# Will this change to a Trainium2 kernel pass its check?

The kernel runs 3 model parts in a row (retnet, hunyuan, clip) on the 8 cores of one Trainium2 chip. It is written with Tile and Bass and kept as a source tree under src/, which a build step joins into one file. The check builds it, runs it in the instruction-level simulator with the race detector on, and compares the outputs with a reference. The source before the change passes.

## The change

~~~diff
--- a/src/hunyuan/loads.py
+++ b/src/hunyuan/loads.py
@@ -13,10 +13,10 @@
     heads.append((L.hrows[4:20, :], ins["b_cq"].rearrange("(h e) -> h e", e=E)))
     b01 = [(L.b01[:, i, :], ins["b_mod"][i * D:(i + 1) * D].rearrange("(p t) -> p t", t=KT)) for i in range(2)]
     return [
-        Load("cond", [(L.cond[:], ins["cond"][:, :])], [L.cond[:]], "early"),
-        Load("b01", b01, [L.b01[:]], "early"),
-        Load("bqkv", spread, [L.bqkv[:]], "early"),
-        Load("bqkv", heads, [L.hrows[:]], "early"),
+        Load("cond", [(L.cond[:], ins["cond"][:, :])], [L.cond[:]]),
+        Load("b01", b01, [L.b01[:]]),
+        Load("bqkv", spread, [L.bqkv[:]]),
+        Load("bqkv", heads, [L.hrows[:]]),
     ]
 def plan_wmod(L, key, c0, n, area, pieces=1):
     m = n // pieces
@@ -35,7 +35,8 @@
     L.wqkv = [Tiled(L.ins[n], standing("wqkv", L.areas["w_qkv"]), inner=KT) for n in ("w_q", "w_k", "w_v")]
     return [load for w in L.wqkv for load in w.loads("w_qkv")]
 def prefetch(L):
-    L.stream.load("hunyuan", early_vectors(L) + plan_mod01(L) + plan_wqkv(L))
+    cond, *vectors = early_vectors(L)
+    L.stream.load("hunyuan", [cond, *plan_mod01(L), *plan_wqkv(L), *vectors])
 def plan_text(L):
     L.memx = L.tile("memx", [128, 2, D_TXT], BF)
     L.wckv = L.tile("wckv", [128, 2, 8, SL], BF)
--- a/src/retnet/plan.py
+++ b/src/retnet/plan.py
@@ -13,5 +13,5 @@
 qk5 gate4 M4 rope5 O0 v5 V5 X0 O1 s5 fade5 g5 G5 X1
 """
 ORDER_LAST_MIX = "pv5 ln5 o2 gate5 r2 T5"
-ORDER_FFN = "O3 X2 U0 X3 O4 H0", "U1 X4 O5 t1 X5 h1", "U2 U3 H2 U4 H3 U5 H4 D0 H5 Y0 D1 Y1 D2 Y2", "D3 Y3", "D4 Y4"
+ORDER_FFN = "O3 X2 U0 X3", "O4 H0 U1 X4", "O5 t1 X5 h1", "U2 U3 H2 U4 H3 U5 H4 D0 H5 Y0 D1 Y1 D2 Y2", "D3 Y3", "D4 Y4"
 
--- a/src/schedule.py
+++ b/src/schedule.py
@@ -31,16 +31,17 @@
     retnet.open_ffn(r, [h.m01], ["m01"])
     retnet.feed_forward(r, 0)
     silu_cond(h)
+    retnet.feed_forward(r, 1)
     share_mod01(h, r.ffn_block)
-    retnet.feed_forward(r, 1)
+    retnet.feed_forward(r, 2)
     retnet.open_rows(r)
-    retnet.feed_forward(r, 2)
+    retnet.feed_forward(r, 3)
     natural_log(h)
     hunyuan.prepare(h)
     h.x = [rows(r.rows[b][:]) for b in sorted(r.rows)]
-    retnet.feed_forward(r, 3)
+    retnet.feed_forward(r, 4)
     finish_mod01(h)
-    retnet.feed_forward(r, 4)
+    retnet.feed_forward(r, 5)
     ln_stats(h, 0)
     ln_apply(h, 0)
     retnet.last_rows(r)
~~~

## Review

The diff reorders loads in prefetch, drops the "early" argument from four Load entries, and moves share_mod01 behind a new second piece of feed_forward. This look at src/hunyuan/loads.py asks what plan_mod01 is, and which areas the reordered loads name.

~~~text
$ cat -n src/hunyuan/loads.py | sed -n '1,60p'
1	from src.common.names import BF
2	from src.common.stream import Gate, Load
3	from src.common.weights import Tiled, as_rows, on_every, row_of, standing
4	from src.hunyuan.config import D, D_TXT, E, KT, SL
5	def early_vectors(L):
6	    ins = L.ins
7	    L.cond = L.tile("cond", [1, SL], BF)
8	    L.b01 = L.tile("b01", [128, 2, KT], BF)
9	    L.bqkv = L.tile("bqkv", [128, 3 * SL], BF)
10	    L.hrows = L.tile("hrows", [20, E], BF)
11	    spread = [on_every(L.bqkv[:, i * SL:(i + 1) * SL], ins[n]) for i, n in enumerate(("b_q", "b_k", "b_v"))]
12	    heads = [(L.hrows[i:i + 1, :], row_of(ins[n])) for i, n in enumerate(("g_qn", "g_kn", "g_cqn", "g_ckn"))]
13	    heads.append((L.hrows[4:20, :], ins["b_cq"].rearrange("(h e) -> h e", e=E)))
14	    b01 = [(L.b01[:, i, :], ins["b_mod"][i * D:(i + 1) * D].rearrange("(p t) -> p t", t=KT)) for i in range(2)]
15	    return [
16	        Load("cond", [(L.cond[:], ins["cond"][:, :])], [L.cond[:]], "early"),
17	        Load("b01", b01, [L.b01[:]], "early"),
18	        Load("bqkv", spread, [L.bqkv[:]], "early"),
19	        Load("bqkv", heads, [L.hrows[:]], "early"),
20	    ]
21	def plan_wmod(L, key, c0, n, area, pieces=1):
22	    m = n // pieces
23	    src, out, plan, late = L.ins["w_mod"], [], [], []
24	    for i in range(pieces):
25	        wa, wb = (area.tile(n, [rows, m], BF) for n, rows in (("wma", 128), ("wmb", 48)))
26	        cols = slice(c0 + i * m, c0 + i * m + m)
27	        plan.append(Load(f"{key}{i}", [(wa[:], src[0:128, cols])], [wa[:]]))
28	        late.append(Load(f"{key}b", [(wb[:], src[128:176, cols])], [wb[:]]))
29	        out.append((wa, wb))
30	    return out, plan + late
31	def plan_mod01(L):
32	    L.wm01, plan = plan_wmod(L, "mod01_", 0, 22 * 128, L.areas["w_mod01"], pieces=2)
33	    return plan
34	def plan_wqkv(L):
35	    L.wqkv = [Tiled(L.ins[n], standing("wqkv", L.areas["w_qkv"]), inner=KT) for n in ("w_q", "w_k", "w_v")]
36	    return [load for w in L.wqkv for load in w.loads("w_qkv")]
37	def prefetch(L):
38	    L.stream.load("hunyuan", early_vectors(L) + plan_mod01(L) + plan_wqkv(L))
39	def plan_text(L):
40	    L.memx = L.tile("memx", [128, 2, D_TXT], BF)
41	    L.wckv = L.tile("wckv", [128, 2, 8, SL], BF)
42	    weights = [(L.wckv[:, i, :, :], L.ins[n].rearrange("(p t) n -> p t n", t=8)) for i, n in enumerate(("w_ck", "w_cv"))]
43	    return [
44	        Load("text", [(L.memx[:], L.ins["mem"].rearrange("(t p) n -> p t n", p=128))], [L.memx[:]]),
45	        Load("text", weights, [L.wckv[:]]),
46	    ]
47	def late_vectors(L, key):
48	    ins = L.ins
49	    L.vrows = L.tile("vrows", [83, 128], BF)
50	    at, L.vcol, rows = 0, {}, []
51	    for name, lo in (("b_mod", 2 * D), ("b_o", 0), ("b_co", 0), ("b_down", 0), ("b_up", 0)):
52	        n = ins[name].shape[0] // 128 - lo // 128
53	        rows.append(as_rows(L.vrows, at, ins[name][lo:lo + 128 * n]))
54	        L.vcol[name] = at
55	        at += n
56	    L.bckv = L.tile("bckv", [128, 2 * SL], BF)
57	    spread = [on_every(L.bckv[:, i * SL:(i + 1) * SL], ins[n]) for i, n in enumerate(("b_ck", "b_cv"))]
58	    return [Load(key, rows, [L.vrows[:]]), Load(key, spread, [L.bckv[:]])]
59	def load_rest(L):
60	    L.wm2, plan_m2 = plan_wmod(L, "mod2_", 22 * 128, 11 * 128, L.areas["w_mod2"])
~~~

The lines show prefetch giving L.stream.load one list of entries, with "early" as the fourth field of four entries. This look at src/common/stream.py asks what the fourth field selects, which queue issues each load, and what semaphore or gate each load uses.

~~~text
$ cat -n src/common/stream.py | sed -n '1,75p'
1	from contextlib import contextmanager
2	from dataclasses import dataclass, field
3	from src.common.order import after, seen_by
4	@dataclass
5	class Load:
6	    key: str
7	    moves: list
8	    tiles: list = field(default_factory=list)
9	    lane: str = "bulk"
10	    after: str = ""
11	@dataclass
12	class Gate:
13	    sem: object
14	class Stream:
15	    RING = 30
16	    def __init__(self, tc):
17	        self.tc, self.nc = tc, tc.nc
18	        self.queues = {"bulk": tc.nc.sync, "early": tc.nc.scalar, "own": tc.nc.gpsimd}
19	        self.ring = [tc.alloc_semaphore(f"stream{i}") for i in range(self.RING)]
20	        self.gates = 0
21	        self.sems = {}
22	        self.flight = []
23	    def gate(self):
24	        self.gates += 1
25	        return self.tc.alloc_semaphore(f"gate{self.gates}")
26	    def take(self, keys):
27	        assert len(keys) <= self.RING, keys
28	        taken = dict(zip(keys, self.ring))
29	        self.ring = self.ring[len(keys):] + self.ring[:len(keys)]
30	        return taken
31	    @contextmanager
32	    def section(self, name, plan, done=None):
33	        loads = [x for x in plan if isinstance(x, Load)]
34	        counts = {}
35	        for x in loads:
36	            counts[x.key] = counts.get(x.key, 0) + 16 * len(x.moves)
37	        own = dict.fromkeys(x.key for x in loads if x.lane == "own")
38	        self.sems = self.take([key for key in counts if key not in own])
39	        done = {} if done is None else done
40	        for key, sem in self.sems.items():
41	            done[sem, counts[key]] = [t for x in loads if x.key == key for t in x.tiles]
42	        self.sems |= {key: self.tc.alloc_semaphore(f"own_{key}") for key in own}
43	        with self.nc.named_scope("load_" + name), self.tc.tile_critical(name="load_" + name, done=done):
44	            for item in plan:
45	                if isinstance(item, Gate):
46	                    self.nc.sync.wait_ge(item.sem, 1)
47	                    continue
48	                queue = self.queues[item.lane]
49	                if item.after:
50	                    queue.wait_ge(self.sems[item.after], counts[item.after])
51	                for out, src in item.moves:
52	                    queue.dma_start(out=out, in_=src).then_inc(self.sems[item.key], 16)
53	            yield self.sems
54	    def load(self, name, plan, seen=None):
55	        if seen is not None:
56	            seen_by(self.nc.sync, [seen])
57	        with self.section(name, plan):
58	            pass
59	    def hold(self, engine, key):
60	        with self.tc.tile_critical(name=f"hold_{key}", done={}):
61	            engine.wait_ge(self.sems[key], 16)
62	    def later(self, plan, seen=None, behind=None):
63	        if seen is not None:
64	            seen_by(self.nc.sync, [seen])
65	        for item in plan:
66	            for out, src in item.moves:
67	                dma = self.queues[item.lane].dma_start(out=out, in_=src)
68	                if behind is not None:
69	                    after(self.tc, dma, behind, "loads go between the exchanges")
70	    def paced(self, out, src, depth, due=None):
71	        dma = self.nc.sync.dma_start(out=out, in_=src)
72	        if len(self.flight) >= depth:
73	            after(self.tc, dma, self.flight[-depth], "limit the weight loads in flight")
74	        if due is not None:
75	            after(self.tc, dma, due, "pace the weight stream")
~~~

src/common/stream.py lines 18 and 48 put "early" on nc.scalar and the default "bulk" on nc.sync, so four loads move to sync; lines 38 to 41 hand ring semaphores out in key order. This look at src/schedule.py from the fourth hunk asks where prefetch, share_mod01 and feed_forward stand in the program order.

~~~text
$ cat -n src/schedule.py | sed -n '1,75p'
1	from src.clip import layer as clip
2	from src.clip import loads as clip_loads
3	from src.hunyuan import layer as hunyuan
4	from src.hunyuan import loads as hunyuan_loads
5	from src.retnet import layer as retnet
6	from src.common.handover import LeftOver, own_rows
7	from src.common.names import rows
8	from src.clip.config import Layer as Clip
9	from src.hunyuan.config import Layer as Hunyuan, RUN
10	from src.hunyuan.mod import finish_mod01, mod01_tiles, natural_log, share_mod01, silu_cond
11	from src.hunyuan.qkv import ln_apply, ln_stats
12	from src.retnet.ffn import rows_sent, store_rows
13	def run(program, ins, outs):
14	    with program.tc.manual_schedule():
15	        program.consts.make()
16	        r = retnet.start(program, ins["retnet"], outs[0])
17	        retnet.attention(r)
18	        h = Hunyuan(program, ins["hunyuan"], outs[1])
19	        hunyuan_loads.prefetch(h)
20	        retnet.last_mix(r)
21	        retnet_to_hunyuan(r, h)
22	        hunyuan.heads(h)
23	        hunyuan.output(h)
24	        hunyuan.cross(h)
25	        hunyuan.second_norm(h)
26	        c = Clip(program, ins["clip"], outs[2])
27	        hunyuan_to_clip(h, c)
28	        program.exchange.close()
29	def retnet_to_hunyuan(r, h):
30	    mod01_tiles(h)
31	    retnet.open_ffn(r, [h.m01], ["m01"])
32	    retnet.feed_forward(r, 0)
33	    silu_cond(h)
34	    share_mod01(h, r.ffn_block)
35	    retnet.feed_forward(r, 1)
36	    retnet.open_rows(r)
37	    retnet.feed_forward(r, 2)
38	    natural_log(h)
39	    hunyuan.prepare(h)
40	    h.x = [rows(r.rows[b][:]) for b in sorted(r.rows)]
41	    retnet.feed_forward(r, 3)
42	    finish_mod01(h)
43	    retnet.feed_forward(r, 4)
44	    ln_stats(h, 0)
45	    ln_apply(h, 0)
46	    retnet.last_rows(r)
47	    ln_stats(h, 1)
48	    ln_apply(h, 1)
49	    hunyuan.open_first(h)
50	    own_rows(h.block, h.own[:], r.ys[:], "own", RUN)
51	    rows_sent(r)
52	    for b in (5, 0, 1, 2, 3, 4):
53	        store_rows(r, b)
54	    hunyuan_loads.load_rest(h)
55	def hunyuan_to_clip(h, c):
56	    clip_loads.prefetch(c)
57	    tokens = clip.token_tiles(c, hunyuan.D)
58	    hunyuan.open_last(h, list(c.tokens.values()), [f"rows{t}" for t in tokens])
59	    clip.prepare(c)
60	    hunyuan.down(h, tokens)
61	    arrivals = {("rows", "a"): 0.0, ("rows", "b"): 5.0, ("part", 4): 4.0, ("part", 5): 8.0}
62	    last = hunyuan.last_steps(h, tokens, ("rows", "c"))
63	    clip.both_layers(c, arrivals, last, LeftOver(h.program, [o[:] for o in h.o], h.out))
~~~

Lines 31 to 35 show open_ffn declares key "m01" and share_mod01 runs on r.ffn_block between two feed_forward pieces, which the change spreads out. This look at src/hunyuan/mod.py, the module schedule.py line 10 imports from, asks what share_mod01 and silu_cond issue, and on which engines.

~~~text
$ cat -n src/hunyuan/mod.py | sed -n '1,75p'
1	from src.common.matmul import accumulate, product, split
2	from src.common.names import ACT, ALU, AX, BF
3	from src.common.order import scoped
4	from src.hunyuan.config import D, KT, SL
5	COLS = [slice(128 * j, 128 * j + 128) for j in range(3 * KT)]
6	@scoped
7	def silu_cond(L):
8	    nc = L.nc
9	    c = L.bank("cond", [128, 2])
10	    product(nc, c[:, 0:1], [(L.cond[0:1, 0:128], L.ones[0:1, 0:1])])
11	    product(nc, c[0:48, 1:2], [(L.cond[0:1, 128:SL], L.ones[0:1, 0:1])])
12	    t = L.tile("silt", [128, 2])
13	    L.sil = L.tile("sil", [128, 2, 2], BF)
14	    nc.vector.memset(t[:], 0.0)
15	    nc.scalar.activation(t[:, 0:1], c[:, 0:1], ACT.Tanh, scale=0.5)
16	    nc.scalar.activation(t[0:48, 1:2], c[0:48, 1:2], ACT.Tanh, scale=0.5)
17	    nc.vector.tensor_scalar(t[:], t[:], 0.5, 0.5, ALU.mult, ALU.add)
18	    nc.vector.tensor_tensor(t[:, 0:1], t[:, 0:1], c[:, 0:1], ALU.mult)
19	    nc.vector.tensor_tensor(t[0:48, 1:2], t[0:48, 1:2], c[0:48, 1:2], ALU.mult)
20	    split(nc, L.sil, t[:])
21	def natural_log(L):
22	    L.nc.scalar.preload_act_table_set("natural_log_exp_and_others")
23	@scoped
24	def mod_matvec(L, pieces, cols, part):
25	    nc, n = L.nc, len(cols)
26	    ps = L.bank("mod", [128, len(pieces) * n, 2])
27	    for k, rows in ((0, 128), (1, 48)):
28	        accumulate(nc, [(ps[:, i * n + j, :], w[k][:, c], L.sil[0:rows, k, :], i + j + k == 0, k == 1)
29	                        for i, w in enumerate(pieces) for j, c in enumerate(cols)])
30	    nc.vector.tensor_reduce(part, ps[:], AX.X, ALU.add)
31	def mod_finish(L, every, dst, bias):
32	    nc = L.nc
33	    nc.vector.tensor_reduce(dst, every.rearrange("p r t -> p t r"), AX.X, ALU.add)
34	    nc.vector.tensor_tensor(dst, dst, bias, ALU.add)
35	def mod01_tiles(L):
36	    L.m01 = L.tile("m01", [128, 8, 2 * KT])
37	    L.part01 = L.tile("part01", [128, 2 * KT])
38	    L.mod01 = L.tile("mod01", [128, 2 * KT])
39	def share_mod01(L, block):
40	    mod_matvec(L, L.wm01, [slice(t, D, KT) for t in range(KT)], L.part01[:])
41	    block.broadcast(L.m01[:], L.part01[:], "m01", repeat="R p t -> S p R t")
42	def finish_mod01(L):
43	    mod_finish(L, L.m01[:], L.mod01[:], L.b01[:].rearrange("p i t -> p (i t)"))
44	    L.nc.vector.tensor_scalar(L.mod01[:, KT:], L.mod01[:, KT:], 1.0, None, ALU.add)
45	def share_mod2(L):
46	    part = L.tile("part2", [128, KT])
47	    mod_matvec(L, L.wm2, COLS[0:KT], part[:])
48	    L.block.broadcast(L.m2[:], part[:], "m2", repeat="R p t -> S p R t")
49	def share_mod345(L):
50	    part = L.tile("part345", [128, 3 * KT])
51	    mod_matvec(L, L.wm345, COLS, part[:])
52	    L.block.broadcast(L.m345[:], part[:], "m345", repeat="R p t -> S p R t")
53	def finish_mod(L, i, n):
54	    every = L.m2[:] if i == 2 else L.m345[:, :, (i - 3) * KT:(i - 3 + n) * KT]
55	    at = slice((i - 2) * KT, (i - 2 + n) * KT)
56	    mod_finish(L, every, L.modT[:, at], L.vecT[:, at])
~~~

src/hunyuan/mod.py lines 39 to 41 make share_mod01 a bank "mod" product and a block.broadcast of key "m01"; line 43 reads m01 in finish_mod01. This look at src/retnet/ffn.py, named in schedule.py line 12, asks what the steps share with that block.

~~~text
$ cat -n src/retnet/ffn.py | sed -n '1,80p'
1	from src.common.handover import rows_to_all, store
2	from src.common.matmul import product
3	from src.common.names import ACT, ALU, BF, CORES, P, rows, slots
4	from src.retnet.attn import turn_rows
5	from src.retnet.config import CW, DV, KD, LAST_HALF, NB, NE, NJ, SENT
6	def up_proj(L, b):
7	    L.u_ps[b] = L.bank("u_ps", [P, DV])
8	    x1 = lambda c, j: L.x1r[b][:, c, j * P:(j + 1) * P].bitcast(BF)
9	    pairs = [(x1(*divmod(k, NJ)), L.wup.row(k)) for k in range(KD)]
10	    product(L.nc, L.u_ps[b][:], pairs)
11	def gelu(L, b):
12	    L.hid[b] = L.scratch("hid", [P, DV], BF)
13	    L.nc.scalar.activation(L.hid[b][:], L.u_ps[b][:], ACT.Gelu_apprx_tanh, scale=L.rs2[b][:])
14	def turn_hid(L, b):
15	    L.hidT[b] = turn_rows(L, L.hid[b], "hidT")
16	def share_hid(L, b):
17	    parts = ((0, NE // 2, f"hid{b}"), (NE // 2, NE, LAST_HALF)) if b == NB - 1 else ((0, NE, f"hid{b}"),)
18	    for j0, j1, slot in parts:
19	        L.ffn_block.broadcast(slots(L.hr[b][:, :, j0:j1]), rows(L.hidT[b][:, j0:j1]), slot, read=SENT)
20	def hid_sent(L):
21	    L.ffn_block.wait_reads(SENT, NB + 1, L.hidT.values())
22	def down_pairs(L, b, cols=slice(0, CW), js=range(NE)):
23	    return [(L.hr[b][:, c, j, :], L.wdn.row(c * NE + j)[:, cols]) for c in range(CORES) for j in js]
24	def down_proj(L, b):
25	    ps = L.bank("d_ps", [P, CW])
26	    product(L.nc, ps[:], down_pairs(L, b))
27	    finish(L, b, ps, slice(0, CW))
28	def last_down_proj(L):
29	    b, n = NB - 1, CW // 2
30	    halves = [(L.bank("d_ps", [P, n]), slice(i * n, (i + 1) * n)) for i in range(2)]
31	    early, late = range(NE // 2), range(NE // 2, NE)
32	    for ps, cols in halves:
33	        product(L.nc, ps[:], down_pairs(L, b, cols, early), closes=False)
34	    for ps, cols in halves:
35	        product(L.nc, ps[:], down_pairs(L, b, cols, late), opens=False)
36	        finish(L, b, ps, cols)
37	def finish(L, b, ps, cols):
38	    L.nc.vector.tensor_tensor(out=L.ys[:, b, cols], in0=ps[:], in1=L.x1[b][:, cols], op=ALU.add)
39	def hand_rows(L, b, cols=slice(0, CW), part=""):
40	    rows_to_all(L.rows_block, L.rows[b], L.ys[:, b, :], f"row{b}{part}", cols, read=SENT)
41	def rows_sent(L):
42	    L.rows_block.wait_reads(SENT, NB + 1, [L.ys])
43	def store_rows(L, b):
44	    out = L.out[b * P:(b + 1) * P, :].rearrange("t (c d) -> t c d", c=CORES)
45	    store(L.program, L.nc.sync, out, L.rows[b][:])
~~~

src/retnet/ffn.py line 19 broadcasts hid slots on L.ffn_block, the same kind of block call as share_mod01's "m01", with read counts waited on at line 21. This look at src/common/exchange.py, following block.broadcast, asks which semaphores count.

~~~text
$ cat -n src/common/exchange.py | sed -n '1,80p'
1	from contextlib import ExitStack
2	from src.common.arms import ARMS, Me, popcount
3	from src.common.names import CHIP, CORES, ENG
4	def numbered(**counts):
5	    return [f"{name}{i}" for name, n in counts.items() for i in range(n)]
6	class Exchange:
7	    RING = 25
8	    def __init__(self, tc):
9	        self.tc, self.block = tc, None
10	    def open_first(self, landing, slot):
11	        return self.open(landing, numbered(unused=self.RING - 1) + [slot])
12	    def open(self, landing, slots, reads=0, **how):
13	        self.close()
14	        stack = ExitStack()
15	        assert len(slots) + reads <= self.RING, "the ring is too small"
16	        landing = [t[:] for t in landing]
17	        cc = stack.enter_context(self.tc.collective(replica_groups=CHIP, shared_outs=landing, sems=len(slots) + reads, **how))
18	        self.block = Block(self.tc, cc, stack, slots)
19	        return self.block
20	    def close(self):
21	        if self.block is not None:
22	            self.block.settle(0)
23	            self.block.stack.close()
24	            self.block = None
25	class Block:
26	    def __init__(self, tc, cc, stack, slots):
27	        self.tc, self.cc, self.stack = tc, cc, stack
28	        self.slot = dict(zip(slots, cc.sems))
29	        self.reads = list(cc.sems[len(slots):])
30	        self.reading = []
31	    def broadcast(self, dst, src, slot, alone=False, read=None, **pattern):
32	        cc, pattern = self.cc, pattern or {"repeat": "R p f -> S p R f"}
33	        local = None if read is None else self.slot[read]
34	        inc = cc.remote_dma_broadcast_einops(dst, src, remote_sem=self.slot[slot], local_sem=local, **pattern)
35	        cc.wait_inc(self.slot[slot], inc, acquire=[dst], block_collective=alone)
36	        return cc.last_trigger
37	    def wait_reads(self, slot, count, sources):
38	        inc = count * self.tc.nc.gpsimd.remote_dma_broadcast_local_sem_inc
39	        self.cc.wait_inc(self.slot[slot], inc, acquire_for_writing=[t[:] for t in sources], block_collective=True)
40	    def send(self, slot, build, mask, sources, landing, increments, receivers=range(CORES)):
41	        self.settle(len(self.reads) - 1)
42	        arrived, read = self.slot[slot], self.reads[0]
43	        self.reads.append(self.reads.pop(0))
44	        for arm in self.tc.SwitchCoreId([ENG.Pool], n=ARMS):
45	            me = Me(arm, arrived)
46	            self.cc.remote_dma_fused(build(me), local_sem=read)
47	            if len(receivers) < CORES and me.core in receivers:
48	                self.cc.wait_inc(arrived, increments, acquire=landing)
49	        self.reading.append((slot, read, popcount(mask), sources))
50	        if len(receivers) == CORES:
51	            self.cc.wait_inc(arrived, increments, acquire=landing)
52	    def settle(self, left):
53	        while len(self.reading) > left:
54	            _, read, count, sources = self.reading.pop(0)
55	            self.cc.wait_inc(read, count, acquire_for_writing=sources, block_collective=True)
56	    def release(self, slot):
57	        while any(pending[0] == slot for pending in self.reading):
58	            self.settle(len(self.reading) - 1)
~~~

src/common/exchange.py lines 31 to 36 send a broadcast and register its wait, with local_sem None unless read is given; line 13 closes the earlier block on open. This look, following feed_forward and the ORDER_FFN table of the diff, asks which functions the letters run and where open_ffn and open_rows list slots.

~~~text
$ grep -rnE 'ORDER_FFN|ffn_block|rows_block|def feed_forward|def open_|def run_steps|ORDER_|areas\[|areas =|w_mod01|silu_cond|"silt"|\.hold\(|prefetch|early' src
src/retnet/startup.py:7:from src.retnet.plan import ORDER_START, WARM
src/retnet/startup.py:127:        run_words(s, ORDER_START, STEPS_START)
src/retnet/layer.py:10:from src.retnet.plan import ORDER_ATTN, ORDER_FFN, ORDER_LAST_MIX
src/retnet/layer.py:25:    L.wo = Tiled(ins["w_o"], standing("wo", L.areas["w_o"]), inner=NE)
src/retnet/layer.py:26:    L.wup = Tiled(ins["w_up"], standing("wup", L.areas["w_up"]), inner=NJ)
src/retnet/layer.py:30:    L.stream.hold(L.nc.gpsimd, "v7")
src/retnet/layer.py:32:    L.stream.hold(L.nc.gpsimd, "q1")
src/retnet/layer.py:46:    run_words(L, ORDER_ATTN, STEPS)
src/retnet/layer.py:48:    run_words(L, ORDER_LAST_MIX, STEPS)
src/retnet/layer.py:49:def open_ffn(L, landing, slots):
src/retnet/layer.py:55:    L.ffn_block = L.exchange.open(landing, slots, stream="ffn")
src/retnet/layer.py:57:def open_rows(L):
src/retnet/layer.py:62:    L.rows_block = L.exchange.open([*L.rows.values()], row_slots, stream="rows")
src/retnet/layer.py:63:def feed_forward(L, part):
src/retnet/layer.py:64:    run_words(L, ORDER_FFN[part], STEPS)
src/retnet/plan.py:2:ORDER_START = """
src/retnet/plan.py:8:ORDER_ATTN = """
src/retnet/plan.py:15:ORDER_LAST_MIX = "pv5 ln5 o2 gate5 r2 T5"
src/retnet/plan.py:16:ORDER_FFN = "O3 X2 U0 X3 O4 H0", "U1 X4 O5 t1 X5 h1", "U2 U3 H2 U4 H3 U5 H4 D0 H5 Y0 D1 Y1 D2 Y2", "D3 Y3", "D4 Y4"
src/retnet/ffn.py:19:        L.ffn_block.broadcast(slots(L.hr[b][:, :, j0:j1]), rows(L.hidT[b][:, j0:j1]), slot, read=SENT)
src/retnet/ffn.py:21:    L.ffn_block.wait_reads(SENT, NB + 1, L.hidT.values())
src/retnet/ffn.py:31:    early, late = range(NE // 2), range(NE // 2, NE)
src/retnet/ffn.py:33:        product(L.nc, ps[:], down_pairs(L, b, cols, early), closes=False)
src/retnet/ffn.py:40:    rows_to_all(L.rows_block, L.rows[b], L.ys[:, b, :], f"row{b}{part}", cols, read=SENT)
src/retnet/ffn.py:42:    L.rows_block.wait_reads(SENT, NB + 1, [L.ys])
src/retnet/loads.py:24:    L.w = {name: Tiled(L.ins["w_" + name], standing("w" + name, L.areas["proj"]), inner=NJ) for name in "qkvg"}
src/retnet/loads.py:50:    bulk, early = ([start_load(L, n, lane) for n in names.split()] for lane, names in (("bulk", LOADS), ("early", LOADS_EARLY)))
src/retnet/loads.py:51:    return bulk + early + [Load("own", own, lane="own", after=OWN_AFTER)]
src/retnet/loads.py:53:    places = 3 * [L.areas["w_down"]] + [L.areas["keep"]]
src/retnet/out.py:25:    block = L.mix_block if b in EARLY else L.ffn_block
src/hunyuan/config.py:26:    "cond": "early", "b01": "early", "bqkv": "early", "sil": "early", "part01": "early",
src/hunyuan/config.py:27:    "hrows": "early", "m01": "m01", "mod01": "m01", "own": "own", "memx": "memx", "memT": "memT", "wckv": "w_ckv",
src/hunyuan/config.py:40:PLACED = "w_o_a w_o_b w_mod01 w_mod2 w_mod345 w_qkv w_cq w_co_a w_co_b w_up w_down o_a o_b"
src/hunyuan/layer.py:18:from src.hunyuan.plan import ORDER_ATTENTION, ORDER_CROSS, ORDER_HEADS, ORDER_OUTPUT
src/hunyuan/layer.py:32:def open_first(L):
src/hunyuan/layer.py:51:    run_words(L, ORDER_HEADS, STEPS)
src/hunyuan/layer.py:55:        run_words(L, ORDER_ATTENTION, STEPS)
src/hunyuan/layer.py:63:    run_words(L, ORDER_OUTPUT, STEPS)
src/hunyuan/layer.py:64:def open_second(L):
src/hunyuan/layer.py:78:    run_words(L, ORDER_CROSS, STEPS)
(85 lines in all)
~~~

The grep printed tables at src/hunyuan/config.py lines 26 and 40 that put cond, b01, bqkv, sil, part01 in "early" and name PLACED areas, but did not show which functions the letters run. This look at config.py asks where cond, w_mod01 and w_qkv lie, and whose bytes they take over.

~~~text
$ cat -n src/hunyuan/config.py | sed -n '1,75p'
1	from src.common.arena import Banks
2	from src.common.matmul import warm
3	from src.common.names import EVERY
4	from src.common.program import Stages
5	T, D, H, E = 768, 1408, 16, 88
6	KT = D // 128
7	NT = T // 128
8	M_TXT, D_TXT = 256, 1024
9	HID = 6144 // 8
10	HT = HID // 128
11	SL = D // 8
12	OWN = T // 8
13	HALF = OWN // 2
14	RUN = 16
15	SCALE = 0.106600358
16	EPS = 1e-6
17	def input_shard_spec():
18	    cols, rows, vec = (None, EVERY), (EVERY, None), (EVERY,)
19	    return {
20	        "cond": cols, "w_mod": rows,
21	        "w_q": cols, "w_k": cols, "w_v": cols, "b_q": vec, "b_k": vec, "b_v": vec,
22	        "w_ck": cols, "w_cv": cols, "b_ck": vec, "b_cv": vec,
23	        "w_up": cols, "b_up": vec, "w_down": rows,
24	    }
25	AREA_OF = {
26	    "cond": "early", "b01": "early", "bqkv": "early", "sil": "early", "part01": "early",
27	    "hrows": "early", "m01": "m01", "mod01": "m01", "own": "own", "memx": "memx", "memT": "memT", "wckv": "w_ckv",
28	    "Kall": "kept_a", "Vall": "kept_a", "mixg": "kept_a", "kc": "kept_a", "vc": "kept_a", "x1T": "kept_a",
29	    "x1b": "kept_a", "mixT": "kept_a", "qT": "heads", "kT": "heads", "V": "heads", "hT": "hT",
30	    "qc": "second", "cT": "second", "x2rows": "second", "rall": "second", "x2tok": "second", "cAll": "gathered",
31	    "mix2": "cross", "x2b": "cross", "csq": "cross", "gate": "gate", "hid": "hid", "xb": "xb", "recv": "recv",
32	    "": "kept_b",
33	}
34	ROTATING = {
35	    "xh": ("xn", 4), "pt": ("pt", 3), "mix": ("mix", 2), "u": ("kept_a", 2), "p": ("cross", 2), "cpt": ("cross", 2),
36	    "q2": ("cross", 2), "part": ("part", 3), "u3": ("u3", 3), "t4": ("t4", 2),
37	    **{name: ("kept_b", 2) for name in ("sq", "rec", "cneg", "crec")}, "lnst": ("kept_b", 3), "z": ("kept_b", 3),
38	    **{name: ("kept_b", 4) for name in ("ss", "zn", "neg", "negb")},
39	}
40	PLACED = "w_o_a w_o_b w_mod01 w_mod2 w_mod345 w_qkv w_cq w_co_a w_co_b w_up w_down o_a o_b"
41	class Layer(Stages):
42	    def __init__(self, program, ins, out):
43	        super().__init__(program, "hunyuan", ins, out, AREA_OF, ROTATING, PLACED.split())
44	        self.bank = Banks(self.arena, "hunyuan")
45	    def warm_pe(self, n):
46	        warm(self.nc, self.bank("warm", [128, 512])[:], self.wide[:, 0:128], self.wide[:], n)
~~~

src/hunyuan/config.py lines 25 to 40 name areas, not offsets; it did not show whose bytes lie under "early", w_mod01 or w_qkv. This look greps early, w_mod01, w_qkv and other names in src/common to ask in which file the offsets and predecessors of each area are set.

~~~text
$ grep -rnE '\b(early|w_mod01|w_qkv|m01|w_down|w_up|w_o|proj|keep|x1r|scores|hid|hr|rows|rest|ys|x1|mix)\b.*([0-9]{4,}|Area|area|place|Span|under|over)' src/common
src/common/handover.py:30:        self.rows = program.nc.dram_tensor("left_over_rows", shape, BF)[:, :, :, :]
src/common/memory.py:8:place("retnet", 512, keep=20960)
src/common/memory.py:9:place("retnet", 21504, w_o=16384, w_up=16384, landing=49152, small=2112, sends=5728, xts=24672, proj=56320, cycle=8192, attn=12288)
src/common/memory.py:11:place("retnet", "retnet.landing", hidden_a=24576, rows=24576)
src/common/memory.py:13:place("retnet", "retnet.xts", w_down=12288)
src/common/memory.py:14:place("retnet", "retnet.proj", **{"hunyuan.w_mod01": 11264}, x1=4096)
src/common/memory.py:17:place("hunyuan", "retnet.keep", w_o_a=16896, own=4096)
src/common/memory.py:19:place("hunyuan", "retnet.w_o", heads=11264, memx=4096)
src/common/memory.py:20:place("hunyuan", "retnet.w_o", gathered=16896, part=8448)
src/common/memory.py:23:place("hunyuan", "retnet.rows", x=24576)
src/common/memory.py:24:place("hunyuan", "retnet.xall", w_qkv=11616)
src/common/memory.py:26:place("hunyuan", "hunyuan.work", w_mod2=8288, pt=13824, mix=2112)
src/common/memory.py:29:place("hunyuan", "hunyuan.text", memT=4096, w_ckv=5632, early=1920, m01=1024)
src/common/memory.py:33:place("hunyuan", "hunyuan.w_o_a", w_up=16896)
src/common/memory.py:35:place("hunyuan", "hunyuan.w_cq", w_down=16896, gate=5632, hid=9216, recv=16896)
src/common/memory.py:37:place("clip", "hunyuan.w_up", xn=7680)
src/common/memory.py:38:place("clip", "hunyuan.w_up", late=15744, **{"hunyuan.o_b": 1152})
src/common/memory.py:39:place("clip", "hunyuan.gathered", h0=6400, hid=6400, x=3200)
src/common/memory.py:40:place("clip", "hunyuan.part", hm=6400, mix=2048, own=5120)
src/common/memory.py:42:place("clip", "hunyuan.w_down", w_up=25600, w_down=25600, other=7680, smask=10240, pt=4096)
src/common/memory.py:45:place("clip", "hunyuan.kept_a", w_qkv=20480, masks=2560, rows=960, tokens_bc=7680, yall=15360, ha=6400)
src/common/memory.py:46:place("clip", "clip.tokens_bc", w_o=7680)
~~~

The grep pointed to src/common/memory.py, where line 24 puts w_qkv at retnet.xall, line 14 puts w_mod01 in retnet.proj, and line 29 puts early in hunyuan.text. This look asks what retnet.xall and hunyuan.text resolve to and how a tile waits for the former owner of its bytes.

~~~text
$ cat -n src/common/memory.py | sed -n '1,80p'
1	END = 212832
2	AREAS = {"fixed": (0, 512)}
3	def place(layer, on, **sizes):
4	    at = AREAS[on][0] if isinstance(on, str) else on
5	    for name, size in sizes.items():
6	        AREAS[name if "." in name else f"{layer}.{name}"] = at, size
7	        at += size
8	place("retnet", 512, keep=20960)
9	place("retnet", 21504, w_o=16384, w_up=16384, landing=49152, small=2112, sends=5728, xts=24672, proj=56320, cycle=8192, attn=12288)
10	place("retnet", "retnet.landing", own_rows=1344, ga8=704, xown=22528, xr=16384, cs=3072, gap=3072, zero=1024, squares=1024)
11	place("retnet", "retnet.landing", hidden_a=24576, rows=24576)
12	place("retnet", "retnet.xts", xT=12288, xall=12384)
13	place("retnet", "retnet.xts", w_down=12288)
14	place("retnet", "retnet.proj", **{"hunyuan.w_mod01": 11264}, x1=4096)
15	place("retnet", 160512, hidden_b=24576, tail=24704)
16	place("retnet", "retnet.sends", y=3072)
17	place("hunyuan", "retnet.keep", w_o_a=16896, own=4096)
18	place("hunyuan", "retnet.hidden_a", hT=16896)
19	place("hunyuan", "retnet.w_o", heads=11264, memx=4096)
20	place("hunyuan", "retnet.w_o", gathered=16896, part=8448)
21	place("hunyuan", "hunyuan.part", w_o_b=14080, spare=1792)
22	place("hunyuan", "hunyuan.part", xn=11264)
23	place("hunyuan", "retnet.rows", x=24576)
24	place("hunyuan", "retnet.xall", w_qkv=11616)
25	place("hunyuan", "retnet.small", work=24640, middle=16896, text=13824, kept_a=32800, kept_b=21248)
26	place("hunyuan", "hunyuan.work", w_mod2=8288, pt=13824, mix=2112)
27	place("hunyuan", "hunyuan.work", cross=24640)
28	place("hunyuan", "hunyuan.work", t4=7168, xb=10688, u3=4608)
29	place("hunyuan", "hunyuan.text", memT=4096, w_ckv=5632, early=1920, m01=1024)
30	place("hunyuan", "hunyuan.text", second=13824)
31	place("hunyuan", "retnet.landing", w_cq=30976, w_co_a=16896)
32	place("hunyuan", "hunyuan.middle", w_co_b=14080)
33	place("hunyuan", "hunyuan.w_o_a", w_up=16896)
34	place("hunyuan", "hunyuan.w_cq", w_mod345=16896)
35	place("hunyuan", "hunyuan.w_cq", w_down=16896, gate=5632, hid=9216, recv=16896)
36	place("clip", "hunyuan.own", tokens_a=2816, **{"hunyuan.o_a": 1280})
37	place("clip", "hunyuan.w_up", xn=7680)
38	place("clip", "hunyuan.w_up", late=15744, **{"hunyuan.o_b": 1152})
39	place("clip", "hunyuan.gathered", h0=6400, hid=6400, x=3200)
40	place("clip", "hunyuan.part", hm=6400, mix=2048, own=5120)
41	place("clip", "hunyuan.spare", cols=1792)
42	place("clip", "hunyuan.w_down", w_up=25600, w_down=25600, other=7680, smask=10240, pt=4096)
43	place("clip", "hunyuan.middle", probs=8960, y=7680)
44	place("clip", "hunyuan.text", recv=9600, temp=4224)
45	place("clip", "hunyuan.kept_a", w_qkv=20480, masks=2560, rows=960, tokens_bc=7680, yall=15360, ha=6400)
46	place("clip", "clip.tokens_bc", w_o=7680)
47	STAGES = {
48	    "retnet start": """
49	        fixed r.keep r.w_o r.w_up r.own_rows r.ga8 r.xown r.xr r.cs r.gap r.zero r.squares r.xT r.xall r.proj r.cycle r.attn""",
50	    "retnet attention": "fixed r.keep r.w_o r.w_up r.landing r.small r.sends r.w_down r.xall r.proj r.cycle r.attn",
51	    "retnet ffn": """
52	        fixed r.keep r.w_o r.w_up r.landing r.small r.sends r.w_down r.x1 r.hidden_b r.tail
53	        h.w_mod01 h.w_qkv h.early h.m01""",
54	    "retnet rows": """
55	        fixed r.keep r.hidden_a r.rows r.small r.y r.w_down r.x1 r.hidden_b r.tail
56	        h.w_mod01 h.m01 h.xn h.w_qkv h.heads h.early""",
57	    "hunyuan heads": """
58	        fixed h.hT h.own h.heads h.memx h.m01 h.xn h.x h.w_qkv h.early h.w_mod2 h.memT h.w_ckv h.kept_a h.kept_b""",
59	    "hunyuan attention": """
60	        fixed h.w_o_a h.own h.heads h.memx h.m01 h.w_o_b h.pt h.mix h.w_co_b h.memT h.w_ckv h.kept_a h.kept_b""",
61	    "hunyuan cross": "fixed h.w_o_a h.w_o_b h.w_cq h.w_co_a h.w_co_b h.cross h.second h.kept_a h.kept_b h.gathered",
62	    "hunyuan up": """
63	        fixed h.w_up h.gathered h.part h.w_down h.gate h.hid h.recv h.t4 h.xb h.u3 h.second h.kept_b
64	        c.tokens_a c.w_qkv c.masks c.rows c.tokens_bc c.cols""",
65	    "hunyuan down": """
66	        fixed h.o_a h.o_b h.part h.w_down h.hid h.recv h.t4 h.second h.kept_b
67	        c.tokens_a c.w_qkv c.masks c.rows c.tokens_bc c.cols""",
68	    "clip start": """
69	        fixed h.o_a h.o_b c.xn c.tokens_a c.h0 c.hid c.x c.hm c.mix c.own c.cols c.other c.w_qkv c.masks c.rows
70	        c.tokens_bc c.yall c.ha""",
71	    "clip": """
72	        fixed h.o_a h.o_b c.late c.h0 c.hid c.x c.hm c.mix c.own c.cols c.w_up c.w_down c.other c.smask c.pt c.probs
73	        c.y c.recv c.temp c.w_qkv c.masks c.rows c.w_o c.yall c.ha""",
74	}
75	def check(stage, names):
76	    full = {"r": "retnet", "h": "hunyuan", "c": "clip"}
77	    spans = [(*AREAS[".".join(full.get(part, part) for part in name.split("."))], name) for name in names.split()]
78	    spans.sort()
79	    for (at, size, name), (start, _, other) in zip(spans, [*spans[1:], (END, 0, "the end")]):
80	        assert at % 32 == 0 and at + size <= start, (stage, name, other)
~~~

The lines of src/common/memory.py put w_qkv (123552 to 135168) in retnet.xall, and w_mod01 and early in retnet.proj; they show no wait mechanism. Hazards: PSUM banks "cond" and "mod" while u_ps[0], u_ps[1] live; ring reuse; sync order; m01 sends. Which banks do u_ps, cond, mod take, and which functions do the letters run?

~~~text
$ grep -rnE 'u_ps|class Banks|BANKS|banks\b|[^a-z_](cond|mod)=|"(cond|mod|o_ps|x_ps|turn|tp)"|up_proj|\bgelu\b|"[OXUHht]":|[^a-z](O|X|U|H|h|t)=' src
src/retnet/proj.py:16:def wide_proj(name, banks):
src/retnet/proj.py:18:        ps = getattr(L, banks)[b] = L.bank(banks, [P, DV], F32)
src/retnet/config.py:39:TILES = "qk_ps v_ps g_ps qk V sg st_ps pT mix_ps ln mixg mixT mr o_ps x1 x1b x1s x1r rs2 u_ps hid hidT hr rows"
src/retnet/startup.py:71:        out, gain = L.xown[:, piece(b)].bitcast(BF).rearrange("p (j t) -> p j t", t=P), each(L.cols[:, 0:NJ], P)
src/retnet/startup.py:112:    "x": Start.turn_x, "own": Start.own_columns, "t": Start.turn_own, "r": Start.turn_rope, "w": Start.keep_warm,
src/retnet/layer.py:7:from src.retnet.ffn import down_proj, gelu, hand_rows, hid_sent, last_down_proj, share_hid, turn_hid, up_proj
src/retnet/layer.py:19:    "o": out_proj, "r": residual, "O": chain(out_proj, residual), "X": send_x1,
src/retnet/layer.py:20:    "U": chain(second_rms, up_proj, gelu), "t": turn_hid, "h": share_hid, "H": chain(turn_hid, share_hid),
src/retnet/attn.py:16:            in1=L.fade[:, 4 * i * P:(4 * i + n) * P].rearrange("p (d t) -> p d t", t=P), op=ALU.mult,
src/retnet/ffn.py:6:def up_proj(L, b):
src/retnet/ffn.py:7:    L.u_ps[b] = L.bank("u_ps", [P, DV])
src/retnet/ffn.py:10:    product(L.nc, L.u_ps[b][:], pairs)
src/retnet/ffn.py:11:def gelu(L, b):
src/retnet/ffn.py:13:    L.nc.scalar.activation(L.hid[b][:], L.u_ps[b][:], ACT.Gelu_apprx_tanh, scale=L.rs2[b][:])
src/retnet/loads.py:34:        move = L.xr[:, b0:b1, cols], ins["x"][b0 * P:b1 * P, cols].rearrange("(b t) d -> t b d", t=P)
src/retnet/loads.py:40:            "cos": lambda: (L.cs[0][:], ins["cos"].rearrange("(b t) i -> t b i", t=P)),
src/retnet/loads.py:41:            "sin": lambda: (L.cs[1][:], ins["sin"].rearrange("(b t) i -> t b i", t=P)),
src/retnet/loads.py:47:        (L.xs[:], L.ins["x"][:, mine].rearrange("(b t) d -> t b d", t=P)),
src/retnet/out.py:6:    L.o_ps[b] = L.bank("o_ps", [P, CW])
src/retnet/out.py:22:        out=L.x1s[b][:, 0:NJ * P].bitcast(BF).rearrange("p (j t) -> p j t", t=P), in0=ps[:],
src/hunyuan/config.py:20:        "cond": cols, "w_mod": rows,
src/hunyuan/config.py:26:    "cond": "early", "b01": "early", "bqkv": "early", "sil": "early", "part01": "early",
src/hunyuan/layer.py:22:    "t": turn_tiles, "s": ln_stats, "a": ln_apply, "q": qkv_matmul, "n": qkv_norm, "k": qk_turn, "h": turn_head_vectors,
src/hunyuan/layer.py:23:    "mod": lambda L, i=345: share_mod2(L) if i == 2 else share_mod345(L), "e": first_max,
src/hunyuan/layer.py:24:    "E": exp_scores, "V": weigh_values, "M": score_max, "R": max_row, "X": share_mix,
src/hunyuan/attn.py:49:                      rearrange="R (S j) t f -> S (t j) R f", sizes={"j": RUN, "t": 3})
src/hunyuan/mod.py:9:    c = L.bank("cond", [128, 2])
src/hunyuan/mod.py:26:    ps = L.bank("mod", [128, len(pieces) * n, 2])
src/hunyuan/loads.py:7:    L.cond = L.tile("cond", [1, SL], BF)
src/hunyuan/loads.py:14:    b01 = [(L.b01[:, i, :], ins["b_mod"][i * D:(i + 1) * D].rearrange("(p t) -> p t", t=KT)) for i in range(2)]
src/hunyuan/loads.py:16:        Load("cond", [(L.cond[:], ins["cond"][:, :])], [L.cond[:]], "early"),
src/hunyuan/loads.py:42:    weights = [(L.wckv[:, i, :, :], L.ins[n].rearrange("(p t) n -> p t n", t=8)) for i, n in enumerate(("w_ck", "w_cv"))]
src/hunyuan/qkv.py:25:        tp = L.bank("tp", [128, 1024], BF)
src/common/handover.py:7:    return block.broadcast(own, mine, slot, rearrange="R (S j) t f -> S (t j) R f", sizes={"j": run, "t": tiles, "f": n})
src/common/handover.py:38:    queue.dma_start(out=out, in_=rows, cond=program.rank(queue) == 0)
src/common/arena.py:1:from src.common.memory import AREAS, BANKS, END
src/common/arena.py:12:        self.psum = stack.enter_context(tc.psum_pool(name="banks", bufs=1))
src/common/arena.py:21:class Banks:
src/common/arena.py:23:        self.arena, self.plan = arena, BANKS[layer]
src/common/memory.py:76:    full = {"r": "retnet", "h": "hunyuan", "c": "clip"}
(60 lines in all)
~~~

The grep showed at retnet/layer.py line 20 that U ends with gelu and H is turn and share, and no bank numbers. New hazard: hid[0] now lives across silu_cond, which writes "silt". Which retnet tiles lie in tail, and which banks hold u_ps, cond and mod?

~~~text
$ grep -rnE 'tail|hidden_b|[ "=(]u_ps[ "=:,]|[ "(]mod[ "=:,].*[0-9]|[ "(]cond=|BANKS|def (tile|scratch|bank|area|scoped|place|free|__call__|__getitem__)|(pool|psum|sbuf|arena)\.[a-z_]+\(' src
src/main.py:10:def tile_stack_retnet_hunyuan_clip_b_kernel(tc, ins, outs):
src/retnet/config.py:32:    "sinT": "proj", "qk": "attn", "V": "attn", "hr_a": "hidden_a", "hr_b": "hidden_b", "x1r_late": "tail", "x1_late": "x1", "ys": "y", "": "keep",
src/retnet/config.py:37:    "x1junk": ("small", 1), "mixT": ("sends", 4), "x1s": ("sends", 3), "hid": ("tail", 2), "hidT": ("tail", NB),
src/retnet/config.py:39:TILES = "qk_ps v_ps g_ps qk V sg st_ps pT mix_ps ln mixg mixT mr o_ps x1 x1b x1s x1r rs2 u_ps hid hidT hr rows"
src/retnet/ffn.py:7:    L.u_ps[b] = L.bank("u_ps", [P, DV])
src/hunyuan/layer.py:23:    "mod": lambda L, i=345: share_mod2(L) if i == 2 else share_mod345(L), "e": first_max,
src/hunyuan/plan.py:11:co0 cv3 mT1 mod co1 mT2 w1 co2
src/hunyuan/mod.py:26:    ps = L.bank("mod", [128, len(pieces) * n, 2])
src/common/handover.py:38:    queue.dma_start(out=out, in_=rows, cond=program.rank(queue) == 0)
src/common/arena.py:1:from src.common.memory import AREAS, BANKS, END
src/common/arena.py:17:        return self.sbuf.tile(shape, dtype, name=f"{name}_{self.serial}", offset=offset)
src/common/arena.py:18:    def bank(self, name, shape, dtype, b):
src/common/arena.py:20:        return self.psum.tile(shape, dtype, name=f"{name}_{self.serial}", offset=BANK * b)
src/common/arena.py:23:        self.arena, self.plan = arena, BANKS[layer]
src/common/arena.py:25:    def __call__(self, name, shape, dtype=F32):
src/common/arena.py:27:        return self.arena.bank(name, shape, dtype, int(self.plan[name][k % len(self.plan[name])]))
src/common/arena.py:30:    def __call__(self, name, shape, dtype=F32):
src/common/arena.py:33:        return self.arena.bank(name, shape, dtype, b)
src/common/arena.py:42:        return self.arena.at(self.name, shape, dtype, self.first + k * self.size)
src/common/arena.py:53:    def tile(self, name, shape, dtype, at=None):
src/common/arena.py:54:        return self.arena.at(name, shape, dtype, self.take(name, size_of(shape, dtype), at))
src/common/order.py:20:def scoped(fn):
src/common/memory.py:3:def place(layer, on, **sizes):
src/common/memory.py:15:place("retnet", 160512, hidden_b=24576, tail=24704)
src/common/memory.py:52:        fixed r.keep r.w_o r.w_up r.landing r.small r.sends r.w_down r.x1 r.hidden_b r.tail
src/common/memory.py:55:        fixed r.keep r.hidden_a r.rows r.small r.y r.w_down r.x1 r.hidden_b r.tail
src/common/memory.py:83:BANKS = {
src/common/memory.py:86:        "o_ps": "175767", "x1_ps": "532303", "u_ps": "456405", "hidT_ps": "121726", "d_ps": "3417023",
src/common/memory.py:89:        "cond": "5", "mod": "673", "heads": "7", "tp": "012", "qk": "34", "vv": "56", "tq": "7", "first_max": "012345012015",
src/common/weights.py:5:    def place(i, shape):
src/common/program.py:39:    def area_for(self, name):
src/common/program.py:41:    def tile(self, name, shape, dtype=F32):
src/common/program.py:47:    def scratch(self, name, shape, dtype=F32):
src/common/pipeline.py:5:    def __call__(self, name, count=16):
src/common/pipeline.py:16:    def free(self, room):
src/clip/sends.py:30:    whole = [k.t[f"v_tail{l}"][:] if k.v_tiles(ch, s, l)[2] else v for s, (_, v) in zip(ch.subs, values)]
src/clip/sends.py:36:    def places(me):
src/clip/config.py:56:    "vown": "own", "koth": "other", "voth": "other", "v_tail": "other", "y_": "y", "mask": "masks", "w_o": "w_o",
src/clip/config.py:91:def tile_groups(n, count=MT):
src/clip/project.py:27:        k.tile(f"v_tail{l}", [P, QKV], BF)
(50 lines in all)
~~~

The grep gave the banks (u_ps 456405, o_ps 175767, cond 5, mod 673) and put hid and hidT in retnet.tail, but no offset of silt or hid. By these lines cond and mod meet no live bank. Left open: the place of silt, ring reuse, and the ordering that tile_critical gives. Does the check pass?

## Verdict

1. The change moves cond, b01, bqkv and hrows from nc.scalar to nc.sync (stream.py 18, 48), puts three of them last, and moves silu_cond before O4 H0 and share_mod01 behind U1 X4.
2. Queue: cond is still first in the section, and the section contains no Gate or after. w_qkv lies at 123552 to 135168 in retnet.xall, w_mod01 and early in retnet.proj (memory.py 9 to 29). The stage list "retnet ffn" (lines 51 to 53) has neither xall nor proj, so a wait by sync on later feed-forward work is unlikely.
3. Banks (memory.py 86, 89): silu_cond takes bank 5 while u_ps[0] is in 4; u_ps[1] takes 5 afterwards. The first mod takes 6, after o_ps[4] in 6 and before u_ps[2] in 6. U includes gelu (layer.py 20), so u_ps[1] has its reader issued. No bank conflict follows.
4. Exchange: m01 has its own slot and no read count (exchange.py 31 to 36; mod.py 41). It still goes before open_rows and finish_mod01, in the same order on each core.
5. Ring: the same number of semaphores is taken, in another key order (stream.py 26 to 41). Clearing on reuse was not read and stays open.
6. Most weighty: hid[0] now lives across silu_cond, which writes silt. Exact offsets were not read, so this stays open. A failure there is less likely than a pass.

Forecast: passes.

## The check

~~~text
tile_stack_retnet_hunyuan_clip_b.py: 50 modules, 2917 lines
Relative error of output 0 in the simulator: 4.518e-03
Relative error of output 1 in the simulator: 5.318e-03
Relative error of output 2 in the simulator: 6.667e-03
1 passed
~~~

## What the pass rests on

The check passed, but its lines do not show why, and silt, ring reuse and tile_critical stay open. stream.py lines 39 to 43 pass a done table of semaphore counts and tiles to tile_critical, the link between a moved load and its reader. Where does lib/concourse/tile.py define tile_critical and treat done?

~~~text
$ grep -rnE 'def tile_critical|\bdone\b' lib/concourse/tile.py
(library or docs, not printed)
~~~

lib/concourse/tile.py has no definition of tile_critical; the grep found only the word done, at lines 633, 650 and 2281. Where in lib/concourse is tile_critical declared, and what does its text say of the done argument?

~~~text
$ grep -rnE tile_critical lib/concourse
(library or docs, not printed)
~~~

The grep pointed to lib/concourse/tile_rust.pyi line 849 as the declaration of tile_critical, with line 302 on facts of one body. What does the text after line 849 say about done, and about tiles left out of its lists?

~~~text
$ cat -n lib/concourse/tile_rust.pyi | sed -n '846,922p'
(library or docs, not printed)
~~~

For tile_critical those lines give only the signature, with done as an optional dictionary from semaphore and count to a list, and say nothing of tiles left out. What do the pages in docs say of done=?

~~~text
$ grep -rnE 'done=|`done`|done\[|tile_critical.*done' docs
(library or docs, not printed)
~~~

The grep pointed to docs/trainium-docs/programming-models/02-tile.md lines 118 to 160: done takes whole tiles, DRAM tensors or other memory per semaphore value, the values run from the section's entry, and the example there has a key with no tiles. What does the page say happens to a tile that is left out of every list?

~~~text
$ cat -n docs/trainium-docs/programming-models/02-tile.md | sed -n '132,168p'
(library or docs, not printed)
~~~

In 02-tile.md, lines 160 and 168 answer the question: if done omits a tensor that the context writes, Tile warns and keeps the drains, and it is for the kernel to list values at which the tiles are really finished. The patch below therefore lists bqkv and hrows, which the change loads last on nc.sync, under the cond semaphore, whose load goes first. Does the check then report their readers?

The change sends bqkv and hrows last on nc.sync, behind the weights, and stream.py lines 40 and 41 list both tiles under the count of their own semaphore. The patch lists both tiles under the cond key, reached by the first load of the section. Their readers then wait for a count that says nothing of these two loads, and no other wait read so far covers them. The race detector should report a read of hrows or bqkv that is unordered with its DMA write.

~~~diff
--- a/src/hunyuan/loads.py
+++ b/src/hunyuan/loads.py
@@ -13,10 +13,10 @@
     heads.append((L.hrows[4:20, :], ins["b_cq"].rearrange("(h e) -> h e", e=E)))
     b01 = [(L.b01[:, i, :], ins["b_mod"][i * D:(i + 1) * D].rearrange("(p t) -> p t", t=KT)) for i in range(2)]
     return [
-        Load("cond", [(L.cond[:], ins["cond"][:, :])], [L.cond[:]]),
+        Load("cond", [(L.cond[:], ins["cond"][:, :])], [L.cond[:], L.bqkv[:], L.hrows[:]]),
         Load("b01", b01, [L.b01[:]]),
-        Load("bqkv", spread, [L.bqkv[:]]),
-        Load("bqkv", heads, [L.hrows[:]]),
+        Load("bqkv", spread, []),
+        Load("bqkv", heads, []),
     ]
 def plan_wmod(L, key, c0, n, area, pieces=1):
     m = n // pieces
~~~

Data race: the build likely succeeds, and the race detector likely reports RaceCondition between a sync-queue DMA write of hrows or bqkv and a later read of that tile by a compute engine.

~~~text
tile_stack_retnet_hunyuan_clip_b.py: 50 modules, 2917 lines
E   concourse.bass_interp.WorkerRaceCondition: Worker process crashed during simulation: 1 (exit code 1), 2 (exit code 1), 4 (exit code 1), 6 (exit code 1), 7 (exit code 1), 8 (exit code 1)
E   Worker 1 raised bass_rust.RaceCondition: Single-core race (core 0)
E   READ(bqkv_187_1463) without proper synchronization with prior op WRITE(bqkv_187_1463) that updates stream6 to 32, but this READ only waited on stream6 >= 16. The prior op is SDMA packets on HWDGE queue of SP (qSPDynamicHW) engines 0,1,2,3,4,5,6,7,8,9,10,11,12,13,14,15 (#43 on engine 0).
E   Prior Instruction I-1485 :  SP DMACopy wait:S[stream6]>=16 out=[dt.bfloat16@bqkv_187_1463_set:[[528, 128], [1, 176]]] in=[dt.bfloat16@hunyuan_b_q_set:[[0, 128], [1, 176]]] queue=qSPDynamicHW mode=Copy oob_is_err=True cce_op=AluOpType.bypass single_packet=False ant_dge_precooked=True  update:S[stream6]+=16 layer=timed_kernel/load_hunyuan
E   Current Instruction I-2438 : DVE TensorTensor wait:S[PE_88]>=1151 out=[dt.float32@z_338_2437_set:[[352, 128], [1, 352]]] in=[dt.float32@qk_336_2401_set:[[352, 128], [1, 352]], dt.bfloat16@bqkv_187_1463_set:[[528, 128], [1, 352]]] op=AluOpType.add  update:S[DVE_88]++1 layer=timed_kernel/hunyuan_qkv__qkv_norm0
E   Prior WRITE AP: PhysicalAccessPattern(ap=[[528, 128], [1, 176]], offset=0, dtype=dt.bfloat16, dynamic_ap_info=None, memref='bqkv_187_1463', memsetref='bqkv_187_1463_set', shape_register=None, bass_ap=None)
E   Current READ AP: PhysicalAccessPattern(ap=[[528, 128], [1, 352]], offset=0, dtype=dt.bfloat16, dynamic_ap_info=None, memref='bqkv_187_1463', memsetref='bqkv_187_1463_set', shape_register=None, bass_ap=None)
E   Shadow view of prior WRITE:818
E   Shadow view of current READ:1568
E   Prior Instruction Traceback:
E     File "test_sim_stack_retnet_hunyuan_clip_b.py", line 1161, in test_tile_stack_retnet_hunyuan_clip_b
E       _rtest()
E     File "test_sim_stack_retnet_hunyuan_clip_b.py", line 867, in test_tile_stack_retnet_hunyuan_clip_b
E       _ret = tile_stack_retnet_hunyuan_clip_b_kernel(tc, ins, outs)
E     File "src/main.py:13, in tile_stack_retnet_hunyuan_clip_b_kernel
E       schedule__run(common_program__Program(tc, stack), by_layer, outs)
E     File "src/schedule.py:19, in schedule__run
E       hunyuan_loads__prefetch(h)
E     File "src/hunyuan/loads.py:39, in hunyuan_loads__prefetch
E       L.stream.load("hunyuan", [cond, *hunyuan_loads__plan_mod01(L), *hunyuan_loads__plan_wqkv(L), *vectors])
E     File "src/common/stream.py:57, in load
E       with self.section(name, plan):
E     File "lib/python3.13/contextlib.py", line 141, in __enter__
E     File "src/common/stream.py:52, in section
E       queue.dma_start(out=out, in_=src).then_inc(self.sems[item.key], 16)
E   Current Instruction Traceback:
E     File "test_sim_stack_retnet_hunyuan_clip_b.py", line 1161, in test_tile_stack_retnet_hunyuan_clip_b
E       _rtest()
E     File "test_sim_stack_retnet_hunyuan_clip_b.py", line 867, in test_tile_stack_retnet_hunyuan_clip_b
E       _ret = tile_stack_retnet_hunyuan_clip_b_kernel(tc, ins, outs)
E     File "src/main.py:13, in tile_stack_retnet_hunyuan_clip_b_kernel
E       schedule__run(common_program__Program(tc, stack), by_layer, outs)
E     File "src/schedule.py:22, in schedule__run
E       hunyuan_layer__heads(h)
E     File "src/hunyuan/layer.py:51, in hunyuan_layer__heads
E       common_order__run_words(L, hunyuan_plan__ORDER_HEADS, hunyuan_layer__STEPS)
E     File "src/common/order.py:14, in common_order__run_words
E       steps[name](layer, *map(int, word[len(name):]))
E     File "src/common/order.py:24, in run
...
E     File "src/hunyuan/qkv.py:53, in hunyuan_qkv__qkv_norm
E       nc.vector.tensor_tensor(z[:], qk[:].rearrange("p a (h e) -> p (a h) e", e=hunyuan_config__E), bias[:, 0:4, :], common_names__ALU.add)
E   caused by RuntimeError: in instruction I-2438: OpDebugInfo(OpDebugInfoData { op_name: None, tensorizer_id: None, filename: Some("tile_stack_retnet_hunyuan_clip_b.py"), lineno: Some(906), bass_funcname: Some("hunyuan_qkv__qkv_norm"), kernel_name: Some("test_tile_stack_retnet_hunyuan_clip_b:timed_kernel/hunyuan_qkv__qkv_norm0"), 
E   (The other workers' errors are in this exception's `raised`, and on stderr.)
1 failed
~~~

## Why

In the changed kernel, cond, b01, bqkv and hrows load on nc.sync, and the last three follow the weights. src/common/stream.py lines 40 and 41 list the tiles of each key outside the own lane under that key's semaphore and full count. The try listed bqkv and hrows under cond instead, and the detector raised RaceCondition: a DVE read of bqkv in qkv_norm had only waited on stream6 >= 16, while the prior bqkv DMA write on the SP queue raised stream6 to 32. That bears out the guard for bqkv; the printed error does not name hrows. The runs do not isolate the moved silu_cond and share_mod01, the bank choices or ring reuse. In both passing versions bqkv was listed under the semaphore its own loads raise; listed under the cond semaphore, its read raced.

Read before the verdict: src/hunyuan/loads.py:1-60, src/common/stream.py:1-75, src/schedule.py:1-75, src/hunyuan/mod.py:1-75, src/retnet/ffn.py:1-80, src/common/exchange.py:1-80, src/hunyuan/config.py:1-75, src/common/memory.py:1-80.
